# Will this change to a Trainium2 kernel pass its check?

The kernel runs 3 model parts in a row (gpt2xl, stablelm, starcoder3) on the 8 cores of one Trainium2 chip. It is written with Tile and Bass and kept as a source tree under src/, which a build step joins into one file. The check builds it, runs it in the instruction-level simulator with the race detector on, and compares the outputs with a reference. The source before the change passes.

## The change

~~~diff
--- a/src/common/gemm.py
+++ b/src/common/gemm.py
@@ -1,8 +1,9 @@
 from concourse import mybir
-def chain(m, s, out, bank, pairs, *ready):
+def chain(m, s, out, bank, pairs, *ready, later=None):
     m.pe.wait(*ready, *bank.freed)
     n = len(pairs)
     for k, (lhsT, rhs, *at) in enumerate(pairs):
+        m.pe.wait(*(later or {}).get(k, ()))
         to = out[:, at[0]:at[0] + rhs.shape[-1]] if at else out
         inst = m.nc.tensor.matmul(to, lhsT, rhs, start=k == 0, stop=k == n - 1)
     mark = m.pe.tick(inst)
--- a/src/schedule.py
+++ b/src/schedule.py
@@ -1,5 +1,5 @@
 from concourse import mybir
-from src.common import consts, exchange
+from src.common import consts, exchange, warm
 from src.common.lines import section
 from src.common.stream import tiled
 from src.gpt2xl import attention, down, exchanges, finish, front, head24, loads, norm2, pads, project, up, vectors
@@ -88,6 +88,7 @@
     block(m, x, 5, low)
 def ahead(m, x):
     with section(m, "ahead") as s:
+        weights(m, s, [(m.wo3, "starcoder3_w_o")])
         wide = lambda name: m.ins["starcoder3_" + name][None, :].partition_broadcast(24)
         m.stream.load(s, m.b3w, [(m.b3w[:, a:a + n], wide(name)) for a, name, n in ((0, "b_q", 384), (384, "b_k", 32), (416, "b_v", 32))])
         ready = ahead2.hidden(m, s, m.bank[4:7])
@@ -96,64 +97,56 @@
     with section(m, "ahead_b") as s:
         ahead2.down(m, s, 1, m.bank[1:3], ready)
     enter3.gather_parts(m, x, 1)
-    m.todo.add(hidden2.units(m, m.bank[5:8]))
+    m.todo.add(hidden2.units(m, m.bank[5:8]) + down2.units(m, (m.bank[7], m.bank[5], m.bank[6])))
     with section(m, "finish_b") as s:
-        m.todo.fill(s, 2)
+        m.todo.fill(s, 3)
         finish.run(m, s, (2, 3, 4, 5), m.bank[0:4], c1.CHUNKS)
         enter3.selectors(m, s)
+        m.todo.fill(s, 4)
 def starcoder3_enter(m, x):
     down2.scatter_a(m, x)
+    exchanges.gather_rest(m, x)
     with section(m, "rows3") as s:
         mark = enter3.sums(m, s, m.bank[4])
         enter3.own_columns(m, s, mark)
-        weights(m, s, [(m.wo3, "starcoder3_w_o")], m.pe.mark())
         m.stream.load(s, m.bo3w, [(m.bo3w, m.ins["starcoder3_b_o"][None, :].partition_broadcast(24))])
         m.todo.fill(s)
         mark = enter3.centre(m, s, enter3.spread(m, s, mark, m.bank[0]), m.bank[0])
         m.todo.fill(s)
         project3.run(m, s, enter3.turn(m, s, mark, m.bank[1]), m.bank[2])
     project3.scatter(m, x)
-    exchanges.gather_rest(m, x)
+    exchanges.store_y0(m)
     with section(m, "wait3") as s:
-        m.todo.fill(s, 5)
+        m.todo.fill(s, 6)
+        m.todo.flush(s)
+    assert not m.todo.units
+    for n in range(2):
+        down2.scatter_b(m, x, n)
 def starcoder3_attend(m, x):
-    todo, past, new = m.todo, m.bank[1:3], m.bank[3]
+    past, new = m.bank[1:3], m.bank[3]
     with section(m, "scores3") as s:
-        turned = rotary3.key(m, s)
-        q = rotary3.query(m, s, m.bank[0])
-        views, marks = scores3.past_scores(m, s, q, past)
-        todo.fill(s)
-        new_mark = scores3.new_scores(m, s, rotary3.key_columns(m, s, m.bank[4], turned), new)
-        todo.fill(s)
-        todo.flush(s)
-        m.sp.wait(new_mark)
-    assert not todo.units
-    exchanges.store_y0(m)
-    todo.add(down2.units(m, m.bank[5:8]))
-    with section(m, "values3") as s:
         m.act.tick(m.nc.scalar.activation(m.warm, m.minus_half, mybir.ActivationFunctionType.Exp))
         s.last(m.act, m.warm, m.minus_half)
+        turned = rotary3.key(m, s)
+        views, marks = scores3.past_scores(m, s, rotary3.query(m, s, m.bank[0]), past)
+        new_mark = scores3.new_scores(m, s, rotary3.key_columns(m, s, m.bank[4], turned), new)
+        m.sp.wait(new_mark)
+    exchanges.store_rest(m)
+    with section(m, "values3") as s:
         mark = scores3.minus_max(m, s, views, marks, new_mark, new, past, m.bank[0])
-        todo.fill(s)
         marks = scores3.exponentials(m, s, views, mark, new, past)
-        todo.fill(s)
-        values3.run(m, s, marks, m.bank[4], m.bank[0])
+        values3.run(m, s, marks, m.bank[4], m.bank[5])
     values3.gather(m, x)
-    for n in range(2):
-        with section(m, f"down2_{n}") as s:
-            todo.fill(s, 2 * n)
-            todo.flush(s)
-        down2.scatter_b(m, x, n)
+    with section(m, "finish2") as s:
+        down2.finish(m, s, m.bank[0])
+        warm.keep(m, s, m.bank[7], 8)
+    down2.send(m, x)
 def starcoder3_leave(m, x):
     with section(m, "output3") as s:
-        output3.run(m, s, m.bank[4])
+        output3.run(m, s, m.bank[6])
     output3.gather(m, x)
-    with section(m, "finish2") as s:
-        down2.finish(m, s, m.bank[0])
-    down2.send(m, x)
-    exchanges.store_rest(m)
+    down2.store(m)
     output3.store(m)
-    down2.store(m)
 def phase(m, sems, outs, *stages):
     with exchange.opened(m, outs, sems) as cc:
         x = exchange.Phase(m, cc)
@@ -171,5 +164,5 @@
     phase(m, 3, m.h2T, gpt2xl_middle)
     gpt2xl_up(m)
     phase(m, 13, [*m.recv, m.h1T, m.y0all, m.p16, m.p8], gpt2xl_down, ahead)
-    phase(m, 11, [m.recvA, m.recvB, m.q72, m.kn, m.vn, m.mixall, m.y0rest, m.y1a, m.y1b, m.y2], starcoder3_enter, starcoder3_attend, starcoder3_leave)
+    phase(m, 12, [m.recvA, m.recvB, m.q72, m.kn, m.vn, m.mixall, m.y0rest, m.y1a, m.y1b, m.y2], starcoder3_enter, starcoder3_attend, starcoder3_leave)
 
--- a/src/stablelm/ahead.py
+++ b/src/stablelm/ahead.py
@@ -35,6 +35,5 @@
               for a in (1024 * n, 1024 * n + 512)]
     outs, mark = gemm.beside(m, s, c.NA, 512, banks, chains, ready[0], later={3: ready[1]})
     for g, line in enumerate((m.dve, m.act)):
-        a = 1024 * n + 512 * g
-        flip.copied(m, s, line, m.partA[:, a:a + 512], outs[g], mark, banks[g])
+        flip.copied(m, s, line, m.partA[n][:, 512 * g:512 * g + 512], outs[g], mark, banks[g])
 
--- a/src/stablelm/down.py
+++ b/src/stablelm/down.py
@@ -20,14 +20,16 @@
     sel, y, cut = m.sel[OWN, cols], m.y0[OWN, :], min(512, c.DIN - a)
     return [(sel, y[:, a:a + cut], 0)] + ([(sel, y[:, 0:512 - cut], cut)] if cut < 512 else [])
 def chunk(m, n, bank, s):
+    m.todo.flush(s)
     a, ps = 512 * n, bank.f32[:, 0:512]
     pairs = [(m.hid2[0:c.frows(f), f, :], m.wd2[0:c.frows(f), f, a:a + 512], 0) for f in range(c.FT)]
-    mark = gemm.chain(m, s, ps, bank, pairs + residual(m, slice(64, 192), a))
+    mark = gemm.chain(m, s, ps, bank, pairs + residual(m, slice(64, 192), a), later={4: m.silu_free[0], 5: m.silu_free[1]})
     return lambda s: flip.copied(m, s, (m.dve, m.act)[n % 2], m.part2[n // 2][:, a % 1024:a % 1024 + 512], ps, mark, bank)
 def units(m, banks):
     return [partial(chunk, m, n, banks[n % len(banks)]) for n in range(4)]
 def scatter_a(m, x):
-    x.scatter(m.recvA, m.partA, "R (S a) n -> S (R a) n")
+    for n in range(2):
+        x.scatter(m.recvA[:, 1024 * n:1024 * n + 1024], m.partA[n], "R (S a) n -> S (R a) n")
 def scatter_b(m, x, n):
     x.scatter(m.recvB[:, 1024 * n:1024 * n + 1024], m.part2[n], "R (S a) n -> S (R a) n")
 def finish(m, s, bank):
--- a/src/stablelm/hidden.py
+++ b/src/stablelm/hidden.py
@@ -5,12 +5,12 @@
 from src.stablelm import config as c
 ACT = mybir.ActivationFunctionType
 ALU = mybir.AluOpType
-def gate_weights(m, s, *after):
+def gate_weights(m, s):
+    m.stream.load(s, m.wg, tiled(m.wg, m.ins["stablelm_w_gate"][:, 0:640]))
+def up_weights(m, s):
     g, u = m.ins["stablelm_w_gate"], m.ins["stablelm_w_up"]
-    m.stream.load(s, m.wg, tiled(m.wg, g[:, 0:640]), *after)
+    m.stream.load(s, m.wu, tiled(m.wu, u[:, 0:640]))
     m.stream.load(s, m.wgu, tiled(m.wgu[:, :, 0:64], g[:, 640:704]) + tiled(m.wgu[:, :, 64:128], u[:, 640:704]))
-def up_weights(m, s):
-    m.stream.load(s, m.wu, tiled(m.wu, m.ins["stablelm_w_up"][:, 0:640]))
 def units(m, banks):
     chains = [(f, up) for f in range(c.FT) for up in (False, True)][:2 * c.FT - 1]
     return [partial(chain, m, f, up, banks[n % len(banks)]) for n, (f, up) in enumerate(chains)]
--- a/src/stablelm/plan.py
+++ b/src/stablelm/plan.py
@@ -13,7 +13,7 @@
     m.h1T = p("h1T", "F", 11136, [128, 16, 256])
     m.siluA = p("siluA", "F", 3072, [128, c.FT, c.NA], F32)
     m.hidA = p("hidA", "B", 41504, [128, c.FT, c.NA])
-    m.partA = p("partA", "F", 0, [64, c.D])
+    m.partA = [p(f"partA{n}", "F", 2048 * n, [64, c.D // 2]) for n in range(2)]
     m.recvA = p("recvA", "F", 4736, [64, c.D])
     m.hid2 = p("hid2", "G", 0, [128, c.FT, c.NB])
     m.silu = [p(f"silu{i}", "G", 1536 + 512 * i, [128, c.NB], F32) for i in range(2)]
--- a/src/starcoder3/enter.py
+++ b/src/starcoder3/enter.py
@@ -4,9 +4,8 @@
 from src.starcoder3 import config as c
 ALU = mybir.AluOpType
 def gather_parts(m, x, n):
-    cols = slice(1024 * n, 1024 * n + 1024)
-    x.gather(m.p16[:, cols], m.partA[1:33:2, cols], "R p n -> S (R p) n")
-    x.gather(m.p8[64 * n:64 * n + 64, :], m.partA[33:49:2, cols], "R p n -> S (R p) n")
+    x.gather(m.p16[:, 1024 * n:1024 * n + 1024], m.partA[n][1:33:2, :], "R p n -> S (R p) n")
+    x.gather(m.p8[64 * n:64 * n + 64, :], m.partA[n][33:49:2, :], "R p n -> S (R p) n")
 def selectors(m, s):
     src = m.ident.rearrange("p (g t) -> p g t", g=4).unsqueeze(2).to_broadcast([128, 4, 4, 32])
     mark = m.dve.tick(m.nc.vector.tensor_copy(m.spread.rearrange("p g (h t) -> p g h t", h=4), src))
~~~

## Review

The change queues the stablelm down units already in ahead, to run in section wait3, splits partA and reorders exchanges in src/schedule.py. What does the unchanged schedule run around these points: which sections follow ahead, and in what order?

~~~text
$ cat -n src/schedule.py | sed -n '80,159p'
80	        mark = finish.run(m, s, (0, 1), low, c2.STATS, enter2.statistics(m, s))
81	        centred[0] = enter2.centre(m, s, mark)
82	    block(m, x, 3, low, sums)
83	    with section(m, "turn2") as s:
84	        enter2.turn(m, s, centred[0], m.bank[0])
85	    enter2.gather(m, x)
86	    exchanges.send_y0(m, x)
87	    block(m, x, 4, high, lambda s: project3.key_value_weights(m, s))
88	    block(m, x, 5, low)
89	def ahead(m, x):
90	    with section(m, "ahead") as s:
91	        wide = lambda name: m.ins["starcoder3_" + name][None, :].partition_broadcast(24)
92	        m.stream.load(s, m.b3w, [(m.b3w[:, a:a + n], wide(name)) for a, name, n in ((0, "b_q", 384), (384, "b_k", 32), (416, "b_v", 32))])
93	        ready = ahead2.hidden(m, s, m.bank[4:7])
94	        ahead2.down(m, s, 0, (m.bank[7], m.bank[0]), ready)
95	    enter3.gather_parts(m, x, 0)
96	    with section(m, "ahead_b") as s:
97	        ahead2.down(m, s, 1, m.bank[1:3], ready)
98	    enter3.gather_parts(m, x, 1)
99	    m.todo.add(hidden2.units(m, m.bank[5:8]))
100	    with section(m, "finish_b") as s:
101	        m.todo.fill(s, 2)
102	        finish.run(m, s, (2, 3, 4, 5), m.bank[0:4], c1.CHUNKS)
103	        enter3.selectors(m, s)
104	def starcoder3_enter(m, x):
105	    down2.scatter_a(m, x)
106	    with section(m, "rows3") as s:
107	        mark = enter3.sums(m, s, m.bank[4])
108	        enter3.own_columns(m, s, mark)
109	        weights(m, s, [(m.wo3, "starcoder3_w_o")], m.pe.mark())
110	        m.stream.load(s, m.bo3w, [(m.bo3w, m.ins["starcoder3_b_o"][None, :].partition_broadcast(24))])
111	        m.todo.fill(s)
112	        mark = enter3.centre(m, s, enter3.spread(m, s, mark, m.bank[0]), m.bank[0])
113	        m.todo.fill(s)
114	        project3.run(m, s, enter3.turn(m, s, mark, m.bank[1]), m.bank[2])
115	    project3.scatter(m, x)
116	    exchanges.gather_rest(m, x)
117	    with section(m, "wait3") as s:
118	        m.todo.fill(s, 5)
119	def starcoder3_attend(m, x):
120	    todo, past, new = m.todo, m.bank[1:3], m.bank[3]
121	    with section(m, "scores3") as s:
122	        turned = rotary3.key(m, s)
123	        q = rotary3.query(m, s, m.bank[0])
124	        views, marks = scores3.past_scores(m, s, q, past)
125	        todo.fill(s)
126	        new_mark = scores3.new_scores(m, s, rotary3.key_columns(m, s, m.bank[4], turned), new)
127	        todo.fill(s)
128	        todo.flush(s)
129	        m.sp.wait(new_mark)
130	    assert not todo.units
131	    exchanges.store_y0(m)
132	    todo.add(down2.units(m, m.bank[5:8]))
133	    with section(m, "values3") as s:
134	        m.act.tick(m.nc.scalar.activation(m.warm, m.minus_half, mybir.ActivationFunctionType.Exp))
135	        s.last(m.act, m.warm, m.minus_half)
136	        mark = scores3.minus_max(m, s, views, marks, new_mark, new, past, m.bank[0])
137	        todo.fill(s)
138	        marks = scores3.exponentials(m, s, views, mark, new, past)
139	        todo.fill(s)
140	        values3.run(m, s, marks, m.bank[4], m.bank[0])
141	    values3.gather(m, x)
142	    for n in range(2):
143	        with section(m, f"down2_{n}") as s:
144	            todo.fill(s, 2 * n)
145	            todo.flush(s)
146	        down2.scatter_b(m, x, n)
147	def starcoder3_leave(m, x):
148	    with section(m, "output3") as s:
149	        output3.run(m, s, m.bank[4])
150	    output3.gather(m, x)
151	    with section(m, "finish2") as s:
152	        down2.finish(m, s, m.bank[0])
153	    down2.send(m, x)
154	    exchanges.store_rest(m)
155	    output3.store(m)
156	    down2.store(m)
157	def phase(m, sems, outs, *stages):
158	    with exchange.opened(m, outs, sems) as cc:
159	        x = exchange.Phase(m, cc)
~~~

The lines showed the order: stablelm down units were added at line 132, after scores3, and wo3 was loaded at line 109 behind a PE mark. The question here is about memory: where do partA, hid2, silu, part2, wd2, wu and wgu lie in the plan of stablelm?

~~~text
$ cat -n src/stablelm/plan.py | sed -n '1,50p'
1	from src.common.arena import F32
2	from src.stablelm import config as c
3	def place(m):
4	    p = m.arena.place
5	    m.wg = p("wg", "C", 0, [128, c.KT, 640])
6	    m.wu = p("wu", "C", 20480, [128, c.KT, 640])
7	    m.wgu = p("wgu", "C", 40960, [128, c.KT, 128])
8	    m.wd2 = p("wd2", "A", 0, [128, c.FT, c.D])
9	    m.sel = p("sel", "G", 14976, [96, c.NA + c.NB])
10	    m.xhatl = p("xhatl", "D", 2048, [96, c.D])
11	    m.gained = p("gained", "D", 0, [128, 2, 256], F32)
12	    m.h1own = [p(f"h1own{j}", "G", 13952 + 512 * j, [128, c.KT, 16]) for j in range(2)]
13	    m.h1T = p("h1T", "F", 11136, [128, 16, 256])
14	    m.siluA = p("siluA", "F", 3072, [128, c.FT, c.NA], F32)
15	    m.hidA = p("hidA", "B", 41504, [128, c.FT, c.NA])
16	    m.partA = p("partA", "F", 0, [64, c.D])
17	    m.recvA = p("recvA", "F", 4736, [64, c.D])
18	    m.hid2 = p("hid2", "G", 0, [128, c.FT, c.NB])
19	    m.silu = [p(f"silu{i}", "G", 1536 + 512 * i, [128, c.NB], F32) for i in range(2)]
20	    m.part2 = [p(f"part2{n}", "B", 2048 * n, [128, 1024]) for n in range(2)]
21	    m.recvB = p("recvB", "G", 2560, [128, c.D])
22	    m.y1 = p("y1own", "G", 6656, [24, c.D])
23	    m.st2 = p("st2", "K", 1824, [96, 5, 6], F32)
24	    m.mv2 = p("mv2", "K", 2272, [96, 4], F32)
~~~

The question here is which tiles the plan of starcoder3 places, at which region and offset, so that wo3 and the moved tiles can be compared.

~~~text
$ grep -rnE 'p\(f?"' src
src/starcoder3/plan.py:5:    m.KT3 = p("KT3", "A", 24576, [128, c.PAIRS, c.NJ, 128])
src/starcoder3/plan.py:6:    m.Kn = p("Kn", "E", 0, [128, c.PAIRS, c.NJ, 128])
src/starcoder3/plan.py:7:    m.V3 = p("V3", "E", 0, [128, c.PAIRS, c.NJ, 128])
src/starcoder3/plan.py:8:    m.w3 = p("w3", "B", 0, [128, c.KT, 448])
src/starcoder3/plan.py:9:    m.w3s = p("w3s", "F", 0, [128, 2, c.KT, 32])
src/starcoder3/plan.py:10:    m.b3w = p("b3w", "B", 42272, [24, 448])
src/starcoder3/plan.py:11:    m.p16 = p("p16", "D", 0, [128, c.DIN])
src/starcoder3/plan.py:12:    m.p8 = p("p8", "D", 4096, [128, c.DIN // 2])
src/starcoder3/plan.py:13:    m.wo3 = p("wo3", "B", 21504, [128, c.KT, 384])
src/starcoder3/plan.py:14:    m.gb3 = p("gb3", "K", 1408, [128, 12, 4])
src/starcoder3/plan.py:15:    m.stage3 = p("stage3", "H", 1024, [12, 512])
src/starcoder3/plan.py:16:    m.pick8 = p("pick8", "K", 3808, [128, 48])
src/starcoder3/plan.py:22:    m.y3 = p("y3", "D", 0, [24, 384])
src/starcoder3/plan.py:23:    m.x3own = p("x3own", "D", 1024, [24, 384])
src/starcoder3/plan.py:24:    m.gained3 = p("gained3", "D", 4096, [128, c.KT, 24], F32)
src/starcoder3/plan.py:25:    m.x3 = p("x3", "D", 16640, [128, 512])
src/starcoder3/plan.py:26:    m.xhat3 = p("xhat3", "D", 17664, [128, 512])
src/starcoder3/plan.py:27:    m.spread = p("spread", "D", 10496, [128, 4, 128], F32)
src/starcoder3/plan.py:28:    m.st3 = p("st3", "K", 1952, [128, 6], F32)
src/starcoder3/plan.py:29:    m.mv3 = p("mv3", "K", 2272, [128, 4], F32)
src/starcoder3/plan.py:30:    m.h3T = p("h3T", "B", 39936, [128, c.KT, 24])
src/starcoder3/plan.py:31:    m.q3 = p("q3", "D", 8192, [24, 448], F32)
src/starcoder3/plan.py:32:    m.q3low = p("q3low", "H", 3712, [24, 448], F32)
src/starcoder3/plan.py:34:    m.y2 = p("y2", "E", 0, [24, 8, 384])
src/starcoder3/plan.py:35:    m.y3low = p("y3low", "H", 3712, [24, 384], F32)
src/starcoder3/plan.py:36:    m.mixc = p("mixc", "D", 18432, [128, 24, 24])
src/starcoder3/plan.py:37:    m.q72 = p("q72", "H", 0, [72, 128], F32)
src/starcoder3/plan.py:38:    m.kn = p("kn", "H", 512, [3, 256], F32)
src/starcoder3/plan.py:39:    m.vn = p("vn", "H", 1536, [3, 256], F32)
src/starcoder3/plan.py:40:    m.mixall = p("mixall", "H", 2560, [128, 8, 72])
src/starcoder3/plan.py:41:    m.vnb = p("vnb", "D", 12544, [3, 256])
src/starcoder3/plan.py:42:    m.turn = [p(f"turn{i}", "D", 13056 + 512 * i, [72, 128], F32) for i in range(2)]
src/starcoder3/plan.py:43:    m.turn += [p(f"turn{i}", "D", i * 1024, [3, 256], F32) for i in (2, 3)]
src/starcoder3/plan.py:44:    m.qr = p("qr", "D", 14080, [72, 128])
src/starcoder3/plan.py:45:    m.kr = p("kr", "D", 14336, [3, 256])
src/starcoder3/plan.py:46:    m.qT3 = p("qT3", "D", 14848, [128, 72])
src/starcoder3/plan.py:47:    m.kT3 = p("kT3", "D", 15008, [128, 2, 3])
src/starcoder3/plan.py:48:    m.mx3 = [p(f"mx3{i}", "D", 15040 + 160 * i, [128, 72]) for i in range(3)]
src/starcoder3/plan.py:49:    m.snb = p("snb", "D", 15520, [3, 72])
src/starcoder3/plan.py:50:    m.diag = p("diag", "D", 15680, [72, 72])
(136 lines in all)
~~~

The question here is which files src/ holds, since the imports name a module src.common.warm that the old schedule did not import.

~~~text
$ wc -l src/*
    1 src/NAME
    1 src/__init__.py
  206 src/build.py
    1 src/common/__init__.py
   36 src/common/arena.py
   15 src/common/backlog.py
   41 src/common/consts.py
   32 src/common/exchange.py
   42 src/common/flip.py
   47 src/common/gemm.py
   48 src/common/lines.py
   38 src/common/norm.py
   21 src/common/stream.py
   19 src/common/tables.py
    7 src/common/warm.py
    1 src/gpt2xl/__init__.py
   29 src/gpt2xl/attention.py
   17 src/gpt2xl/config.py
   17 src/gpt2xl/down.py
   21 src/gpt2xl/exchanges.py
   20 src/gpt2xl/finish.py
   64 src/gpt2xl/front.py
   90 src/gpt2xl/head24.py
   34 src/gpt2xl/loads.py
   21 src/gpt2xl/norm1.py
   24 src/gpt2xl/norm2.py
   35 src/gpt2xl/pads.py
   61 src/gpt2xl/plan.py
   35 src/gpt2xl/project.py
   35 src/gpt2xl/qkv.py
   81 src/gpt2xl/scores.py
   34 src/gpt2xl/up.py
   35 src/gpt2xl/vectors.py
   30 src/main.py
  174 src/schedule.py
    1 src/stablelm/__init__.py
   39 src/stablelm/ahead.py
   10 src/stablelm/config.py
   49 src/stablelm/down.py
   39 src/stablelm/enter.py
   34 src/stablelm/hidden.py
   24 src/stablelm/plan.py
    1 src/starcoder3/__init__.py
   11 src/starcoder3/config.py
   30 src/starcoder3/constants.py
   73 src/starcoder3/enter.py
   17 src/starcoder3/keys.py
   16 src/starcoder3/output.py
   60 src/starcoder3/plan.py
   20 src/starcoder3/project.py
   42 src/starcoder3/rotary.py
   65 src/starcoder3/scores.py
   26 src/starcoder3/values.py
 1970 total
~~~

The question here is how hidden units and their chains wait, and whether silu_free and gate_weights exist in the form that the change uses.

~~~text
$ cat -n src/stablelm/hidden.py | sed -n '1,60p'
1	from functools import partial
2	from concourse import mybir
3	from src.common import gemm
4	from src.common.stream import tiled
5	from src.stablelm import config as c
6	ACT = mybir.ActivationFunctionType
7	ALU = mybir.AluOpType
8	def gate_weights(m, s, *after):
9	    g, u = m.ins["stablelm_w_gate"], m.ins["stablelm_w_up"]
10	    m.stream.load(s, m.wg, tiled(m.wg, g[:, 0:640]), *after)
11	    m.stream.load(s, m.wgu, tiled(m.wgu[:, :, 0:64], g[:, 640:704]) + tiled(m.wgu[:, :, 64:128], u[:, 640:704]))
12	def up_weights(m, s):
13	    m.stream.load(s, m.wu, tiled(m.wu, m.ins["stablelm_w_up"][:, 0:640]))
14	def units(m, banks):
15	    chains = [(f, up) for f in range(c.FT) for up in (False, True)][:2 * c.FT - 1]
16	    return [partial(chain, m, f, up, banks[n % len(banks)]) for n, (f, up) in enumerate(chains)]
17	def chain(m, f, up, bank, s):
18	    w, cols = (m.wgu, slice(0, 128)) if f == 5 else (m.wu if up else m.wg, slice(128 * f, 128 * f + 128))
19	    ps, tmp, r = bank.f32[:, 0:c.NB], m.silu[f % 2], c.frows(f)
20	    mark = gemm.chain(m, s, ps, bank, [(w[:, k, cols], m.h1T[:, 4:12, 16 * k:16 * k + 16]) for k in range(c.KT)])
21	    def follow(s):
22	        if not up:
23	            m.act.wait(mark, *m.silu_free[f % 2])
24	            m.silu_ready[f % 2] = m.act.tick(m.nc.scalar.activation(tmp[0:r, :], ps[0:r, :], ACT.Silu))
25	            bank.freed = (m.silu_ready[f % 2],)
26	            s.last(m.act, bank.f32, tmp)
27	        if up or f == 5:
28	            m.dve.wait(mark, m.silu_ready[f % 2])
29	            for here, there in ((slice(0, 64), slice(64, 128)), (slice(64, 128), slice(0, 64))):
30	                inst = m.nc.vector.tensor_tensor(m.hid2[0:r, f, there], tmp[0:r, here], ps[128 - r:128, here], ALU.mult)
31	            d = m.dve.tick(inst)
32	            bank.freed, m.silu_free[f % 2] = (d,), (d,)
33	            s.last(m.dve, bank.f32, tmp, m.hid2)
34	    return follow
~~~

The question here is how src/stablelm/down.py scatters, sends and finishes, and which tiles those functions read.

~~~text
$ cat -n src/stablelm/down.py | sed -n '1,60p'
1	from functools import partial
2	import ml_dtypes
3	import numpy as np
4	from concourse import bass, mybir
5	from src.common import flip, gemm
6	from src.common.consts import rows_of
7	from src.stablelm import config as c
8	ALU = mybir.AluOpType
9	OWN = slice(64, 96)
10	def load_selectors(m, s):
11	    table = np.zeros((8, 32, c.NA + c.NB), np.float32)
12	    for r in range(8):
13	        for a in range(16):
14	            table[r, a, 16 * r + a if r < 4 else 64 + 16 * r + a] = 1
15	            if r < 4:
16	                table[r, 16 + a, 64 + 16 * r + a] = 1
17	    t = m.nc.inline_tensor(table.astype(ml_dtypes.bfloat16), "t_selectors")
18	    m.stream.load(s, m.sel, [(m.sel[OWN, :], t[bass.ds(m.pid, 1)].rearrange("r p n -> (r p) n"))])
19	def residual(m, cols, a):
20	    sel, y, cut = m.sel[OWN, cols], m.y0[OWN, :], min(512, c.DIN - a)
21	    return [(sel, y[:, a:a + cut], 0)] + ([(sel, y[:, 0:512 - cut], cut)] if cut < 512 else [])
22	def chunk(m, n, bank, s):
23	    a, ps = 512 * n, bank.f32[:, 0:512]
24	    pairs = [(m.hid2[0:c.frows(f), f, :], m.wd2[0:c.frows(f), f, a:a + 512], 0) for f in range(c.FT)]
25	    mark = gemm.chain(m, s, ps, bank, pairs + residual(m, slice(64, 192), a))
26	    return lambda s: flip.copied(m, s, (m.dve, m.act)[n % 2], m.part2[n // 2][:, a % 1024:a % 1024 + 512], ps, mark, bank)
27	def units(m, banks):
28	    return [partial(chunk, m, n, banks[n % len(banks)]) for n in range(4)]
29	def scatter_a(m, x):
30	    x.scatter(m.recvA, m.partA, "R (S a) n -> S (R a) n")
31	def scatter_b(m, x, n):
32	    x.scatter(m.recvB[:, 1024 * n:1024 * n + 1024], m.part2[n], "R (S a) n -> S (R a) n")
33	def finish(m, s, bank):
34	    m.pe.wait(*bank.freed)
35	    for k, (lhsT, src) in enumerate(((m.pick8[0:64, 16:48], m.recvA), (rows_of(m, 8, 32), m.recvB))):
36	        for g in range(4):
37	            inst = m.nc.tensor.matmul(bank.f32[32 * g:32 * g + 32, :], lhsT, src[:, 512 * g:512 * g + 512], start=not k, stop=k == 1,
38	                                      tile_position=(0, 32 * g))
39	    mark = m.pe.tick(inst)
40	    s.last(m.pe, m.pick, m.pick8, m.recvA, m.recvB, bank.f32)
41	    marks = [flip.copied(m, s, (m.dve, m.act)[g % 2], m.y1[:, 512 * g:512 * g + 512], bank.f32[32 * g:32 * g + 24, :], mark, bank)
42	             for g in range(4)]
43	    bank.freed = tuple(marks)
44	def send(m, x):
45	    for dst, rows in ((m.y1a, slice(0, 8)), (m.y1b, slice(8, 24))):
46	        x.gather(dst, m.y1[rows, :], "R a n -> S (R a) n")
47	def store(m):
48	    for to, src in ((0, m.y1a), (64, m.y1b[64:128, :]), (128, m.y1b[0:64, :])):
49	        m.nc.sync.dma_start(m.outs[1][to:to + 64, :], src, cond=m.pid == 0, max_dma_last_dim=2048)
~~~

hidden.py line 32 sets silu_free per parity and down.py line 25 has no wait on it, so the new later waits must cover hid2. part2 (B 0) shares its start with w3 (B 0), a first hazard. How does fill pick and flush units?

~~~text
$ cat -n src/common/backlog.py | sed -n '1,15p'
1	from collections import deque
2	class Backlog:
3	    def __init__(self):
4	        self.units, self.late = deque(), None
5	    def add(self, units):
6	        self.units += units
7	    def fill(self, s, n=1):
8	        for _ in range(min(n, len(self.units))):
9	            follow = self.units.popleft()(s)
10	            self.flush(s)
11	            self.late = follow
12	    def flush(self, s):
13	        if self.late:
14	            self.late(s)
15	        self.late = None
~~~

Backlog counts: 11 hidden plus 4 down units, filled 3, 4, 1, 1 and 6 times, so the new assert looks met. The question here is how a chain waits and ticks, and what beside does with later.

~~~text
$ cat -n src/common/gemm.py | sed -n '1,47p'
1	from concourse import mybir
2	def chain(m, s, out, bank, pairs, *ready):
3	    m.pe.wait(*ready, *bank.freed)
4	    n = len(pairs)
5	    for k, (lhsT, rhs, *at) in enumerate(pairs):
6	        to = out[:, at[0]:at[0] + rhs.shape[-1]] if at else out
7	        inst = m.nc.tensor.matmul(to, lhsT, rhs, start=k == 0, stop=k == n - 1)
8	    mark = m.pe.tick(inst)
9	    _listed(m, s, [bank], pairs)
10	    return mark
11	def _listed(m, s, banks, pairs):
12	    seen = set()
13	    for t in (*(bank.f32 for bank in banks), *(t for pair in pairs for t in pair[:2])):
14	        if t.tensor.name not in seen:
15	            seen.add(t.tensor.name)
16	            s.last(m.pe, t)
17	def twins(m, s, rows, cols, bank, pairs, *ready, later=None):
18	    parts = [bank.f32[a:a + rows, 0:cols] for a in (0, 64)]
19	    m.pe.wait(*ready, *bank.freed)
20	    n = len(pairs)
21	    for k, (lhsT, rhs) in enumerate(pairs):
22	        m.pe.wait((later or {}).get(k))
23	        inst = m.nc.tensor.matmul(parts[k % 2], lhsT, rhs, start=k < 2, stop=k >= n - 2, tile_position=(0, 64 * (k % 2)))
24	    mark = m.pe.tick(inst)
25	    _listed(m, s, [bank], pairs)
26	    return parts, mark
27	def beside(m, s, rows, cols, banks, chains, *ready, later=None):
28	    outs = [bank.f32[a:a + rows, 0:cols] for bank, a in zip(banks, (0, 64))]
29	    m.pe.wait(*ready, *banks[0].freed, *banks[1].freed)
30	    for k in range(max(map(len, chains))):
31	        m.pe.wait((later or {}).get(k))
32	        for g in range(2):
33	            for lhsT, rhs, *at in chains[g][k:k + 1]:
34	                a = at[0] if at else 0
35	                inst = m.nc.tensor.matmul(outs[g][:, a:a + rhs.shape[-1]], lhsT, rhs, start=k == 0, stop=k == len(chains[g]) - 1,
36	                                          tile_position=(lhsT.start_partition(), 64 * g))
37	    mark = m.pe.tick(inst)
38	    _listed(m, s, banks, [*chains[0], *chains[1]])
39	    return outs, mark
40	def summed(m, s, out, low, high, tmp, mark, bank):
41	    m.act.wait(mark)
42	    a = m.act.tick(m.nc.scalar.copy(tmp, low))
43	    m.dve.wait(a)
44	    d = m.dve.tick(m.nc.vector.tensor_tensor(out, tmp, high, mybir.AluOpType.add))
45	    bank.freed = (a, d)
46	    s.last(m.act, tmp, bank.f32)
47	    s.last(m.dve, out, tmp, bank.f32)
~~~

The question here is what a section does at its open and close, and how s.last guards a tile.

~~~text
$ cat -n src/common/lines.py | sed -n '1,48p'
1	from contextlib import contextmanager
2	class Line:
3	    def __init__(self, m, name, engine, step=1):
4	        self.name, self.e, self.sem, self.step = name, engine, m.tc.alloc_semaphore("line_" + name), step
5	        self.n, self.seen, self.part = 0, {}, None
6	    def tick(self, inst):
7	        inst.then_inc(self.sem, self.step)
8	        self.n += self.step
9	        return self, self.n, self.part
10	    def wait(self, *marks):
11	        for mark in marks:
12	            if mark is None or mark[2] != self.part or self.seen.get(mark[0].name, 0) >= mark[1]:
13	                continue
14	            self.seen[mark[0].name] = mark[1]
15	            self.e.wait_ge(mark[0].sem, mark[1])
16	    def mark(self):
17	        return self, self.n, self.part
18	    def settle(self):
19	        self.wait(self.mark())
20	class Section:
21	    def __init__(self, m, serial):
22	        self.m, self.ends, self.serial = m, {}, serial
23	    def last(self, line, *tensors):
24	        for t in tensors:
25	            name = t.tensor.name
26	            self.ends.setdefault(name, [self.m.arena.whole[name], {}])[1][line.name] = (line, line.n)
27	    def fill(self, done):
28	        for t, by in self.ends.values():
29	            for line, n in by.values():
30	                done.setdefault((line.sem, n), []).append(t)
31	        for line in self.m.lines:
32	            if line.n:
33	                done.setdefault((line.sem, line.n), [])
34	@contextmanager
35	def section(m, name):
36	    done, s = {}, Section(m, m.sections)
37	    m.sections += 1
38	    for line in m.lines:
39	        line.n, line.seen, line.part = 0, {}, s.serial
40	    with m.tc.tile_critical(name=name, done=done):
41	        yield s
42	        s.fill(done)
43	def make(m):
44	    nc = m.nc
45	    m.sections = 0
46	    m.pe, m.act, m.dve, m.pool, m.sp = (
47	        Line(m, n, e) for n, e in (("pe", nc.tensor), ("act", nc.scalar), ("dve", nc.vector), ("pool", nc.gpsimd), ("sp", nc.sync)))
48	    m.lines = [m.pe, m.act, m.dve, m.pool, m.sp]
~~~

The question here is where gpt2xl places its tiles, mainly in B, C, E, F and G, next to the moved accesses.

~~~text
$ cat -n src/gpt2xl/plan.py | sed -n '1,61p'
1	from src.common.arena import F32
2	from src.gpt2xl import config as c
3	def place(m):
4	    p = m.arena.place
5	    m.hT = [p(f"hT{h}", "D", h * 9984, [128, c.KT, c.HALF]) for h in range(2)]
6	    tiles = ((0, c.CUT), (5376, c.KT - c.CUT), (9984, c.KT))
7	    m.h2T = [p(f"h2T{i}", "D", at, [128, 8, n, 48]) for i, (at, n) in enumerate(tiles)]
8	    m.recv = [p(f"recv{b}", "D", b * 3200, [128, c.D]) for b in range(c.BLOCKS)]
9	    m.wqk = [p(f"wqk{i}", "E", 3328 * i, [128, c.KT, 128]) for i in range(3)]
10	    m.wv = p("wv", "E", 9984, [128, c.KT, 192])
11	    m.w24 = p("w24", "E", 14976, [128, c.KT, 192])
12	    m.xt = [p(f"xt{b}", "A", 3200 * b, [128, c.D]) for b in range(c.BLOCKS)]
13	    m.xhat = [p(f"centred{i}", "F", 3072 + 3200 * i, [128, c.D]) for i in range(3)]
14	    m.PT = [p(f"PT{i}", "F", 7680 + 4608 * i, [128, 6, c.HALF]) for i in range(2)]
15	    m.mix = [p(f"mix{h}", "F", 16896 + 1536 * h, [128, 3, 192]) for h in range(2)]
16	    m.mixown = p("mixown", "F", 0, [96, 8, 192])
17	    m.mixT = p("mixT", "F", 4096, [128, c.KT, 96])
18	    m.xhat2 = p("xhat2", "F", 7680, [96, c.D])
19	    m.h2own = p("h2own", "F", 10880, [128, 2, c.KT, 48])
20	    m.part = [p(f"part{i}", "F", 4736 + 3200 * i, [128, c.D]) for i in range(2)]
21	    m.QT = [p(f"QT{h}", "G", 2304 * h, [128, c.SLOTS, c.HALF]) for h in range(2)]
22	    m.KTr = [p(f"KTr{h}", "G", 4608 + 2304 * h, [128, c.SLOTS, c.HALF]) for h in range(2)]
23	    m.V = p("V", "G", 9216, [128, c.BLOCKS, c.SLOTS, 65])
24	    m.hid = [p(f"hid{h}", "G", 5376 * h, [128, 6, c.HALF]) for h in range(2)]
25	    m.hid6 = [p(f"hid6{h}", "G", 5376 * h + 4608, [128, c.HALF]) for h in range(2)]
26	    m.y0 = p("y0own", "G", 10752, [96, c.D])
27	    m.xres = p("xres", "H", 0, [96, c.D], F32)
28	    m.wo = p("wo", "A", 0, [128, c.KT, c.D])
29	    m.wup = p("wup", "B", 0, [128, c.KT, c.FF])
30	    m.wdn = p("wdn", "B", 21504, [128, 6, c.D])
31	    m.wdn6 = p("wdn6", "B", 40704, [128, 400])
32	    m.wup6 = p("wup6", "F", 13408, [128, c.KT, 128])
33	    m.rowd = p("rowd", "G", 10752, [96, c.D])
34	    m.stage1 = p("stage1", "H", 0, [26, 128])
35	    m.stage1b = p("stage1b", "H", 256, [3, 128])
36	    m.stage1c = p("stage1c", "H", 512, [33, 128])
37	    m.st = [p(f"st{i}", "K", at, [128, 4, 6], F32) for i, at in enumerate((2304, 2112))]
38	    m.mv = [p(f"mv{i}", "K", at, [128, 4], F32) for i, at in enumerate((2400, 2208))]
39	    m.mx = [p(f"mx{i}", "K", at, [128, 3, 2], F32) for i, at in enumerate((1760, 1824))]
40	    m.negm = p("negm", "K", 2432, [128, c.SLOTS, c.BLOCKS])
41	    m.rinv = [p(f"rinv{i}", "K", at, [128, 3], F32) for i, at in enumerate((2496, 2240))]
42	    m.bv = p("bv", "K", 2528, [128, 192])
43	    last_head(m, p)
44	def last_head(m, p):
45	    m.xown = p("xown", "C", 0, [96, c.D])
46	    m.rowb = p("rowb", "C", 3200, [96, c.D])
47	    m.hTown = p("hTown", "C", 6400, [128, c.KT, 96])
48	    m.b24 = p("b24", "C", 8896, [96, 192])
49	    m.qkv24 = p("qkv24", "C", 9280, [96, 192])
50	    m.kT24 = p("kT24", "C", 9664, [64, 96])
51	    m.tables = [p(f"table{i}", "C", 9856 + 3072 * i, [96, 768], F32) for i in range(2)]
52	    m.bounds = [p(f"bound{i}", "C", 16000 + 32 * i, [96, 1], F32) for i in range(4)]
53	    m.masks24 = [p(f"mask24{i}", "C", 16128 + 1536 * i, [96, 768]) for i in range(2)]
54	    m.K24 = p("K24", "C", 19200, [128, 8, 96])
55	    m.V24 = p("V24", "C", 20736, [96, 8, 65])
56	    m.qT24 = p("qT24", "C", 21792, [128, 96])
57	    m.P24 = p("P24", "C", 21984, [96, 8, 96])
58	    m.negm24 = p("negm24", "C", 23520, [96, 1])
59	    m.mx24 = p("mx24", "C", 23552, [96, 2], F32)
60	    m.rinv24 = p("rinv24", "C", 23584, [96, 1], F32)
61	    m.mix24 = p("mix24", "C", 23616, [96, 64])
~~~

down.py chunk 0 lies in wait3; gather_rest now runs ahead of rows3. The plan of starcoder3 put y2 on V3 (E 0); it did not show y0rest, y0all, y1a or y1b. Where are these placed and used, and where are silu_free and zeros set?

~~~text
$ grep -rnE 'y0rest|y0all|m\.y1a|m\.y1b|silu_free|m\.zeros|m\.warm|minus_half|warm\.' src
src/schedule.py:134:        m.act.tick(m.nc.scalar.activation(m.warm, m.minus_half, mybir.ActivationFunctionType.Exp))
src/schedule.py:135:        s.last(m.act, m.warm, m.minus_half)
src/schedule.py:173:    phase(m, 13, [*m.recv, m.h1T, m.y0all, m.p16, m.p8], gpt2xl_down, ahead)
src/schedule.py:174:    phase(m, 11, [m.recvA, m.recvB, m.q72, m.kn, m.vn, m.mixall, m.y0rest, m.y1a, m.y1b, m.y2], starcoder3_enter, starcoder3_attend, starcoder3_leave)
src/common/norm.py:23:    root = m.pool.tick(g.tensor_tensor(mv[:, 2:3], mv[:, 1:2], m.minus_half[lo:lo + n, :], ALU.pow))
src/common/norm.py:28:    s.last(m.pool, mv, m.minus_half)
src/common/warm.py:3:    rhs = m.zeros.unsqueeze(1).to_broadcast([128, 8, 64])
src/common/warm.py:7:    s.last(m.pe, m.ident, m.zeros, bank.f32)
src/common/tables.py:12:    m.minus_half = p("minus_half", "K", 1792, [128, 1], F32)
src/common/tables.py:13:    m.zeros = p("zeros", "K", 1600, [128, 64])
src/common/tables.py:14:    m.warm = p("warm", "K", 1728, [128, 1], F32)
src/common/tables.py:16:    m.silu_free, m.silu_ready, m.todo = [(), ()], [None, None], Backlog()
src/common/tables.py:17:    m.y0all = m.nc.dram_tensor("y0all", [8, 32, 1600], BF16)[:, :, :]
src/common/tables.py:18:    m.y0rest = m.nc.dram_tensor("y0rest", [512, 1600], BF16)[:, :]
src/common/tables.py:19:    m.y1a, m.y1b = (m.nc.dram_tensor(f"y1{n}", [rows, 2048], BF16)[:, :] for n, rows in (("a", 64), ("b", 128)))
src/common/consts.py:13:    g.memset(m.minus_half, -0.5)
src/common/consts.py:14:    g.memset(m.zeros, 0.0)
src/common/consts.py:15:    m.nc.scalar.activation(m.warm, m.minus_half, mybir.ActivationFunctionType.Exp)
src/gpt2xl/front.py:48:                    warm.keep(m, s, m.bank[7], 5)
src/gpt2xl/exchanges.py:13:    x.to_rank0(m.y0all, m.y0[64:96, :])
src/gpt2xl/exchanges.py:16:        m.nc.sync.dma_start(m.outs[0][128 * b:128 * b + 128, :].rearrange("(r a) n -> r a n", r=8), m.y0all[:, 16 * b:16 * b + 16, :],
src/gpt2xl/exchanges.py:19:    x.gather(m.y0rest, m.y0[0:64, :], "R (i a) n -> S (i R a) n", i=4)
src/gpt2xl/exchanges.py:21:    m.nc.sync.dma_start(m.outs[0][256:768, :], m.y0rest, cond=m.pid == 0, max_dma_last_dim=1600)
src/stablelm/down.py:45:    for dst, rows in ((m.y1a, slice(0, 8)), (m.y1b, slice(8, 24))):
src/stablelm/down.py:48:    for to, src in ((0, m.y1a), (64, m.y1b[64:128, :]), (128, m.y1b[0:64, :])):
src/stablelm/hidden.py:23:            m.act.wait(mark, *m.silu_free[f % 2])
src/stablelm/hidden.py:32:            bank.freed, m.silu_free[f % 2] = (d,), (d,)
~~~

tables.py puts y0all, y0rest, y1a and y1b in DRAM, so the early gather_rest lands on no SBUF tile; zeros lies at K 1600 and silu_free starts empty. The question here is what flip.copied waits for and sets, because the chunks of down.py and the partA halves depend on it.

~~~text
$ cat -n src/common/flip.py | sed -n '1,42p'
1	from concourse import mybir
2	ALU = mybir.AluOpType
3	ACT = mybir.ActivationFunctionType
4	def transposes(m, s, src, tiles, banks, split, *ready):
5	    n, lo, out = src.shape[0], src.start_partition(), []
6	    m.pe.wait(*ready)
7	    for i, (a, r) in enumerate(tiles):
8	        bank, at = (banks[0], i) if i < split else (banks[1], i - split)
9	        if not at:
10	            m.pe.wait(*bank.freed)
11	        ps = bank.bf16[0:r, at * n:(at + 1) * n]
12	        inst = m.nc.tensor.transpose(ps, src[:, a:a + r], m.ident[lo:lo + n, lo:lo + n])
13	        out.append([ps, None, bank])
14	        if i + 1 in (split, len(tiles)):
15	            mark = m.pe.tick(inst)
16	            s.last(m.pe, bank.f32)
17	            for o in out:
18	                o[1] = o[1] or mark
19	    s.last(m.pe, src, m.ident)
20	    return out
21	def scaled(m, s, flipped, dst, gains, biases, *free, first=None):
22	    first, marks = first or m.dve, {}
23	    other = m.act if first is m.dve else m.dve
24	    for k, (ps, mark, bank) in enumerate(flipped):
25	        r, out = ps.shape[0], dst(k)
26	        line = first if bank is flipped[0][2] else other
27	        line.wait(mark, *free)
28	        if line is m.dve:
29	            inst = m.nc.vector.tensor_scalar(out, ps, gains(k, r), biases(k, r), ALU.mult, ALU.add)
30	        else:
31	            inst = m.nc.scalar.activation(out, ps, ACT.Identity, bias=biases(k, r), scale=gains(k, r))
32	        if k + 1 == len(flipped) or flipped[k + 1][2] is not bank:
33	            marks[line.name] = line.tick(inst)
34	            bank.freed = (marks[line.name],)
35	            s.last(line, bank.f32, out, gains(k, r), biases(k, r))
36	    return tuple(marks.values())
37	def copied(m, s, line, dst, ps, mark, bank, *free):
38	    line.wait(mark, *free)
39	    mark = line.tick(m.nc.vector.tensor_copy(dst, ps) if line is m.dve else m.nc.scalar.copy(dst, ps))
40	    bank.freed = (mark,)
41	    s.last(line, dst, bank.f32)
42	    return mark
~~~

flip.copied frees the bank by a fresh mark, and no zone K tile printed lies on zeros. What does the check say of the changed kernel?

## Verdict

1. The change splits partA, moves the wo3 and wgu loads, and puts the four down chunks into wait3, with gather_rest before rows3.
2. hid2: chunks used to follow a section end. Now units 9 and 10 (f=4, f=5) run in wait3 too. chunk flushes first, so silu_free[0] and silu_free[1] (hidden.py line 32) hold their DVE marks, waited for at k=4 and k=5. f=0 to 3 end in rows3 or earlier. Closed.
3. Backlog: 3+4+1+1+6 = 15 = 11+4, so the assert holds.
4. Banks: chunks use 7, 5, 6, 7. Each chunk's bank.freed was set by an earlier flush before gemm.chain waits for it. Closed.
5. part2 (B 0, 4096 bytes) lies on w3 (B 0); the order likely comes from Tile.
6. wo3 (B 21504) lies on wdn, read by the down blocks before ahead. hidA (41504) and b3w (42272) lie above its end 39936. The section order is likely enough; Tile's code for it was not read.
7. y0rest, y1a and y1b are DRAM (tables.py lines 18-19). zeros (K 1600 to 1728) is free of the zone K tiles printed.
8. Slots: one more scatter, 12 for 11. recvA in halves follows the recvB form; its acquire code was not read and stays open, as does store order on the sync queue.
9. The weightiest risk is hid2 in step 2, and it is guarded.

Forecast: passes.

## The check

~~~text
tile_stack_gpt2xl_stablelm_starcoder3.py: 46 modules, 1800 lines
Relative error of output 0 in the simulator: 3.959e-03
Relative error of output 1 in the simulator: 5.808e-03
Relative error of output 2 in the simulator: 6.412e-03
1 passed
~~~

## What the pass rests on

The check passed, with relative errors 3.959e-03, 5.808e-03 and 6.412e-03, but does not show why. The choice is the k=5 wait on silu_free[1] in chunk of src/stablelm/down.py. Does the kernel fail when that wait alone is taken away?

In wait3, unit 10 ends with a DVE write of hid2[0:r, 5, :] and chunk 0 then reads hid2 at f=5 on PE. Chunk 0 waits for bank 7, freed by the Silu of unit 8 on ACT, and at k=4 for the DVE mark of unit 9. The write of unit 10 comes later on DVE, after its Silu on ACT. The wait on silu_free[1] at k=5 covers it; without it PE should read these bytes unordered with the write.

~~~diff
--- a/src/stablelm/down.py
+++ b/src/stablelm/down.py
@@ -23,7 +23,7 @@
     m.todo.flush(s)
     a, ps = 512 * n, bank.f32[:, 0:512]
     pairs = [(m.hid2[0:c.frows(f), f, :], m.wd2[0:c.frows(f), f, a:a + 512], 0) for f in range(c.FT)]
-    mark = gemm.chain(m, s, ps, bank, pairs + residual(m, slice(64, 192), a), later={4: m.silu_free[0], 5: m.silu_free[1]})
+    mark = gemm.chain(m, s, ps, bank, pairs + residual(m, slice(64, 192), a), later={4: m.silu_free[0]})
     return lambda s: flip.copied(m, s, (m.dve, m.act)[n % 2], m.part2[n // 2][:, a % 1024:a % 1024 + 512], ps, mark, bank)
 def units(m, banks):
     return [partial(chunk, m, n, banks[n % len(banks)]) for n in range(4)]
~~~

The build should pass and the run should stop in wait3 on hid2, most likely with a RaceCondition between PE and DVE; a message on bytes not last written through hid2 is the second possibility.

~~~text
tile_stack_gpt2xl_stablelm_starcoder3.py: 46 modules, 1800 lines
E   concourse.bass_interp.WorkerRaceCondition: Worker process crashed during simulation: 1 (exit code 1), 2 (exit code 1), 3 (exit code 1), 4 (exit code 1), 5 (exit code 1), 6 (exit code 1), 7 (exit code 1), 8 (exit code 1)
E   Worker 1 raised bass_rust.RaceCondition: Single-core race (core 0)
E   READ(timed_kernel/hid2_207) without proper synchronization with prior op WRITE(timed_kernel/hid2_207) which is DVE instruction #243, but this READ is only synchronized with DVE instructions through #242.
E   Prior Instruction I-3396 : DVE TensorTensor wait:S[line_act]>=97 out=[dt.bfloat16@timed_kernel/hid2_207_set+704:[[768, 64], [1, 64]]] in=[dt.float32@timed_kernel/silu1_209_set:[[128, 64], [1, 64]], dt.float32@bank6_set+32768:[[512, 64], [1, 64]]] op=AluOpType.mult  layer=timed_kernel
E   Current Instruction I-3405 :  PE Matmult out=[dt.float32@bank7_set:[[512, 128], [1, 512]]] in=[dt.bfloat16@timed_kernel/wd2_195_set+10240:[[12288, 64], [1, 512]], dt.bfloat16@timed_kernel/hid2_207_set+640:[[768, 64], [1, 128]]] start_tensor_calc=False stop_tensor_calc=False tile_size=(64, 128) tile_position=(0, 0)  layer=timed_kernel
E   Prior WRITE AP: PhysicalAccessPattern(ap=[[768, 64], [1, 64]], offset=704, dtype=dt.bfloat16, dynamic_ap_info=None, memref='timed_kernel/hid2_207', memsetref='timed_kernel/hid2_207_set', shape_register=None, bass_ap=None)
E   Current READ AP: PhysicalAccessPattern(ap=[[768, 64], [1, 128]], offset=640, dtype=dt.bfloat16, dynamic_ap_info=None, memref='timed_kernel/hid2_207', memsetref='timed_kernel/hid2_207_set', shape_register=None, bass_ap=None)
E   Shadow view of prior WRITE:2083
E   Shadow view of current READ:2087
E   Prior Instruction Traceback:
E     File "test_sim_stack_gpt2xl_stablelm_starcoder3.py", line 1161, in test_tile_stack_gpt2xl_stablelm_starcoder3
E       _rtest()
E     File "test_sim_stack_gpt2xl_stablelm_starcoder3.py", line 867, in test_tile_stack_gpt2xl_stablelm_starcoder3
E       _ret = tile_stack_gpt2xl_stablelm_starcoder3_kernel(tc, ins, outs)
E     File "src/main.py:30, in tile_stack_gpt2xl_stablelm_starcoder3_kernel
E       schedule__run(m)
E     File "src/schedule.py:167, in schedule__run
E       schedule__phase(m, 12, [m.recvA, m.recvB, m.q72, m.kn, m.vn, m.mixall, m.y0rest, m.y1a, m.y1b, m.y2], schedule__starcoder3_enter, schedule__starcoder3_attend, schedule__starcoder3_leave)
E     File "src/schedule.py:154, in schedule__phase
E       stage(m, x)
E     File "src/schedule.py:120, in schedule__starcoder3_enter
E       m.todo.fill(s, 6)
E     File "src/common/backlog.py:9, in fill
E       follow = self.units.popleft()(s)
E     File "src/stablelm/down.py:23, in stablelm_down__chunk
E       m.todo.flush(s)
E     File "src/common/backlog.py:14, in flush
E       self.late(s)
E     File "src/stablelm/hidden.py:30, in follow
E       inst = m.nc.vector.tensor_tensor(m.hid2[0:r, f, there], tmp[0:r, here], ps[128 - r:128, here], stablelm_hidden__ALU.mult)
E   Current Instruction Traceback:
E     File "test_sim_stack_gpt2xl_stablelm_starcoder3.py", line 1161, in test_tile_stack_gpt2xl_stablelm_starcoder3
E       _rtest()
E     File "test_sim_stack_gpt2xl_stablelm_starcoder3.py", line 867, in test_tile_stack_gpt2xl_stablelm_starcoder3
E       _ret = tile_stack_gpt2xl_stablelm_starcoder3_kernel(tc, ins, outs)
E     File "src/main.py:30, in tile_stack_gpt2xl_stablelm_starcoder3_kernel
E       schedule__run(m)
E     File "src/schedule.py:167, in schedule__run
E       schedule__phase(m, 12, [m.recvA, m.recvB, m.q72, m.kn, m.vn, m.mixall, m.y0rest, m.y1a, m.y1b, m.y2], schedule__starcoder3_enter, schedule__starcoder3_attend, schedule__starcoder3_leave)
E     File "src/schedule.py:154, in schedule__phase
...
E     File "src/common/gemm.py:8, in common_gemm__chain
E       inst = m.nc.tensor.matmul(to, lhsT, rhs, start=k == 0, stop=k == n - 1)
E   caused by RuntimeError: in instruction I-3405: OpDebugInfo(OpDebugInfoData { op_name: None, tensorizer_id: None, filename: Some("tile_stack_gpt2xl_stablelm_starcoder3.py"), lineno: Some(415), bass_funcname: Some("common_gemm__chain"), kernel_name: Some("test_tile_stack_gpt2xl_stablelm_starcoder3:timed_kernel"), 
E   (The other workers' errors are in this exception's `raised`, and on stderr.)
1 failed
~~~

## Why

The changed kernel passes. In section wait3 the last hidden unit writes hid2[0:r, 5, :] on DVE, and chunk 0 of src/stablelm/down.py reads it on PE. The chunk first flushes the pending follow, so silu_free[1] holds that DVE mark, and gemm.chain waits for it at k=5. With that wait alone removed, the run failed with RaceCondition: the PE read was synchronized with DVE only through #242, and the write was #243. The runs do not isolate the k=4 wait, the split of partA, the moved loads or the reordered exchanges. The pattern: reads of hid2 held where its writes lay in an earlier section, as before the change, or where PE waited for their DVE mark; the read at f=5 with neither failed.

Read before the verdict: src/schedule.py:80-159, src/stablelm/plan.py:1-50, src/stablelm/hidden.py:1-60, src/stablelm/down.py:1-60, src/common/backlog.py:1-15, src/common/gemm.py:1-47, src/common/lines.py:1-48, src/gpt2xl/plan.py:1-61, src/common/flip.py:1-42.
